# Will this change to a Trainium2 kernel pass its check?

The kernel runs 3 model parts in a row (gte, moonl, ernie) on the 8 cores of one Trainium2 chip. It is written with Tile and Bass and kept as a source tree under src/, which a build step joins into one file. The check builds it, runs it in the instruction-level simulator with the race detector on, and compares the outputs with a reference. The source before the change passes.

## The change

~~~diff
--- a/src/common/exchange.py
+++ b/src/common/exchange.py
@@ -1,12 +1,11 @@
 ALL = [list(range(8))]
-def send(tc, pieces, out):
-    with tc.collective(replica_groups=ALL, shared_outs=[out], sems=1) as cc:
-        total = 0
-        for dst, src, form, pattern in pieces:
-            total += cc.remote_dma_broadcast_einops(dst, src, remote_sem=cc.sems[0], **{form: pattern})
-        cc.wait_inc(cc.sems[0], total, acquire=[out])
-def gather(tc, out, mine):
-    send(tc, [(out, mine, "repeat", "R p f -> S p R f")], out)
-def scatter(tc, out, mine):
-    send(tc, [(out, mine, "rearrange", "R p S f -> S p R f")], out)
+def opened(tc, landing, sems):
+    return tc.collective(replica_groups=ALL, shared_outs=landing, sems=sems)
+def send(cc, sem, out, mine, form, pattern):
+    n = cc.remote_dma_broadcast_einops(out, mine, remote_sem=cc.sems[sem], **{form: pattern})
+    cc.wait_inc(cc.sems[sem], n, acquire=[out])
+def gather(cc, sem, out, mine):
+    send(cc, sem, out, mine, "repeat", "R p f -> S p R f")
+def scatter(cc, sem, out, mine):
+    send(cc, sem, out, mine, "rearrange", "R p S f -> S p R f")
 
--- a/src/moonl/plan.py
+++ b/src/moonl/plan.py
@@ -11,14 +11,14 @@
     p.up = a.at("w1", 22016, "moonl_up", [128, 8, 352])
     p.down = a.at("w1", 27648, "moonl_down", [128, 3, 1024])
     p.wo = a.at("w0", 0, "moonl_wo", [128, 8, 1024])
-    p.cs = a.at("act", 35840, "moonl_cs", [128, 2, 4, 16])
-    p.cs8 = a.at("act", 36096, "moonl_cs8", [128, 2, 4, 128])
-    p.cos = a.at("act", 38144, "moonl_cos", [128, 512])
-    p.sin = a.at("act", 39168, "moonl_sin", [128, 512])
-    p.own_cs = a.at("act", 40192, "moonl_own_cs", [64, 2, 16])
-    p.own_cs4 = a.at("act", 40256, "moonl_own_cs4", [64, 2, 64])
-    p.own_cos = a.at("act", 40512, "moonl_own_cos", [64, 64])
-    p.own_sin = a.at("act", 40640, "moonl_own_sin", [64, 64])
+    p.cs = a.at("act", 38400, "moonl_cs", [128, 2, 4, 16])
+    p.cs8 = a.at("act", 38656, "moonl_cs8", [128, 2, 4, 128])
+    p.cos = a.at("act", 40704, "moonl_cos", [128, 512])
+    p.sin = a.at("act", 41728, "moonl_sin", [128, 512])
+    p.own_cs = a.at("act", 42752, "moonl_own_cs", [64, 2, 16])
+    p.own_cs4 = a.at("act", 42816, "moonl_own_cs4", [64, 2, 64])
+    p.own_cos = a.at("act", 43072, "moonl_own_cos", [64, 64])
+    p.own_sin = a.at("act", 43200, "moonl_own_sin", [64, 64])
     p.sq = a.at("act", 22336, "moonl_sq", [128, 8, 64])
     p.r = a.at("act", 23360, "moonl_r", [128, 64], F32)
     p.h = a.at("act", 23616, "moonl_h", [128, 8, 64])
--- a/src/schedule.py
+++ b/src/schedule.py
@@ -25,8 +25,12 @@
 def run(tc, ins, outs):
     nc = tc.nc
     a, s = Arena(nc), sems.alloc(tc)
-    c, g = consts.place(a), gte_plan.place(a)
-    y0_dram = nc.dram_tensor("y0_gathered", [8, 80, 768], BF)
+    c, g, m, e = consts.place(a), gte_plan.place(a), moonl_plan.place(a), ernie_plan.place(a)
+    y0_dram, y1_dram = nc.dram_tensor("y0_gathered", [8, 80, 768], BF), nc.dram_tensor("y1_gathered", [8, 64, 1024], BF)
+    landing = [t[:] for t in (*g.mix, g.x1_all, g.y_all, y0_dram, m.h_all, m.lk_all, m.mix, m.h2_all, m.y_all, y1_dram, e.x_all, e.z_all, e.y_all)]
+    with tc.manual_schedule(), exchange.opened(tc, landing, 14) as cc:
+        program(tc, nc, ins, outs, cc, a, s, c, g, m, e, y0_dram, y1_dram)
+def program(tc, nc, ins, outs, cc, a, s, c, g, m, e, y0_dram, y1_dram):
     pid = nc.sync.partition_id()
     gte_rows.run(tc, nc, c, g, a, s, ins, nc.vector.partition_id())
     consts.build(nc, c)
@@ -34,59 +38,56 @@
     gte_mix.load_weights(nc, g, ins)
     gte_ffn.load_weights(nc, g, ins)
     gte_project.run(tc, nc, c, g, a, s)
+    moonl_load.load_weights(nc, m, ins)
+    moonl_load.load_ffn_weights(nc, m, ins)
+    ernie_load.load_angles(nc, e, ins)
     consts.vector_columns(nc, c, a.bank_bf(7))
     gte_attend.run(nc, c, g, a)
-    exchange.send(tc, [(g.mix[i][:], g.mix_send[i][:], "rearrange", "R p S i -> S p R i") for i in range(1)], g.mix[0][:])
-    exchange.send(tc, [(g.mix[1][:], g.mix_send[1][:], "rearrange", "R p S i -> S p R i")], g.mix[1][:])
+    for i in range(2):
+        exchange.scatter(cc, i, g.mix[i][:], g.mix_send[i][:])
     gte_mix.run(nc, c, g, a)
-    exchange.gather(tc, g.x1_all[:], g.x1[:].rearrange("p m r -> p (m r)"))
+    exchange.gather(cc, 2, g.x1_all[:], g.x1[:].rearrange("p m r -> p (m r)"))
+    moonl_load.load_mix_weights(nc, m, ins)
+    moonl_load.load_angles(nc, m, ins, pid)
     gte_ffn.run(nc, g, a)
-    exchange.scatter(tc, g.y_all[:], g.y_send[:])
-    gte_finish.run(nc, c, g, a)
-    gte_finish.rows(nc, c, g, a)
-    exchange.send(tc, [(y0_dram[:], g.y0_rows[:], "repeat", "R p f -> S R p f")], y0_dram[:])
-    gte_finish.store(nc, y0_dram, outs[0])
-    m = moonl_plan.place(a)
-    y1_dram = nc.dram_tensor("y1_gathered", [8, 64, 1024], BF)
-    moonl_load.load_angles(nc, m, ins, pid)
-    moonl_load.load_weights(nc, m, ins)
-    moonl_load.load_mix_weights(nc, m, ins)
-    moonl_load.load_ffn_weights(nc, m, ins)
+    exchange.scatter(cc, 3, g.y_all[:], g.y_send[:])
     moonl_load.pack(nc, m)
     moonl_load.spread_angles(nc, m)
     moonl_load.turn_angles(nc, c, m, a)
     nc.gpsimd.memset(m.lk[:], 0.0)
+    gte_finish.run(nc, c, g, a)
     moonl_enter.normed(nc, c, m, a, g.y0)
-    exchange.gather(tc, m.h_all[:], m.h[:].rearrange("p k i -> p (k i)"))
+    exchange.gather(cc, 4, m.h_all[:], m.h[:].rearrange("p k i -> p (k i)"))
     moonl_enter.latents(nc, c, m, a)
-    exchange.send(tc, [(m.lk_all[:].rearrange("p k (r i) -> p k r i", r=8), m.lk[:], "repeat", "R p k i -> S p k R i")], m.lk_all[:])
+    exchange.send(cc, 5, m.lk_all[:].rearrange("p k (r i) -> p k r i", r=8), m.lk[:], "repeat", "R p k i -> S p k R i")
+    gte_finish.rows(nc, c, g, a)
+    exchange.send(cc, 6, y0_dram[:], g.y0_rows[:], "repeat", "R p f -> S R p f")
+    ernie_load.load_weights(nc, e, ins)
+    ernie_load.load_ffn_weights(nc, e, ins)
     moonl_project.run(nc, m, a)
     moonl_attend.run(nc, c, m, a)
-    exchange.scatter(tc, m.mix[:], m.mix_send[:])
-    moonl_mix.run(nc, c, m, a, g.y0)
-    exchange.gather(tc, m.h2_all[:], m.h2[:].rearrange("p k i -> p (k i)"))
-    moonl_ffn.run(nc, m, a)
-    exchange.scatter(tc, m.y_all[:], m.y_send[:])
-    moonl_finish.run(nc, c, m, a)
-    moonl_finish.rows(nc, c, m, a)
-    exchange.send(tc, [(y1_dram[:], m.y1_rows[:], "repeat", "R p f -> S R p f")], y1_dram[:])
-    nc.sync.dma_start(out=outs[1][:].rearrange("(r p) f -> r p f", r=8), in_=y1_dram[:])
-    e = ernie_plan.place(a)
-    ernie_load.load_angles(nc, e, ins)
-    ernie_load.load_weights(nc, e, ins)
-    ernie_load.load_ffn_weights(nc, e, ins)
+    exchange.scatter(cc, 7, m.mix[:], m.mix_send[:])
+    gte_finish.store(nc, y0_dram, outs[0])
     ernie_load.load_values(nc, e, ins)
     ernie_load.build_turn(nc, c, e, a.bank_bf(7))
+    moonl_mix.run(nc, c, m, a, g.y0)
+    exchange.gather(cc, 8, m.h2_all[:], m.h2[:].rearrange("p k i -> p (k i)"))
+    moonl_ffn.run(nc, m, a)
+    exchange.scatter(cc, 9, m.y_all[:], m.y_send[:])
     ernie_load.turn_keys(nc, c, e, a, ins)
+    moonl_finish.run(nc, c, m, a)
     ernie_enter.slices(nc, e, m.y1)
-    exchange.scatter(tc, e.x_all[:], e.x_send[:])
+    exchange.scatter(cc, 10, e.x_all[:], e.x_send[:])
+    moonl_finish.rows(nc, c, m, a)
     ernie_enter.normed(nc, c, e, a)
     ernie_enter.project(nc, c, e, a)
+    exchange.send(cc, 11, y1_dram[:], m.y1_rows[:], "repeat", "R p f -> S R p f")
     ernie_attend.run(nc, c, e, a)
     ernie_mix.part(nc, c, e, a)
-    exchange.gather(tc, e.z_all[:], e.z_part[:])
+    exchange.gather(cc, 12, e.z_all[:], e.z_part[:])
+    nc.sync.dma_start(out=outs[1][:].rearrange("(r p) f -> r p f", r=8), in_=y1_dram[:])
     ernie_mix.normed(nc, c, e, a)
     ernie_ffn.run(nc, e, a)
-    exchange.gather(tc, e.y_all[:], e.y_part[:])
+    exchange.gather(cc, 13, e.y_all[:], e.y_part[:])
     ernie_finish.run(nc, c, e, a, outs[2])
 
~~~

## Review

The change moves fourteen exchanges into one collective under a manual schedule, shifts eight moonl angle tiles upward in "act", and interleaves the three models. What does src/common/arena.py say about how memory is placed?

~~~text
$ grep -rnE . src/common/arena.py
1:from concourse import mybir
2:BF, F32 = mybir.dt.bfloat16, mybir.dt.float32
3:REGIONS = {
4:    "const": (0, 4096),
5:    "w0": (4096, 38912),
6:    "w1": (43008, 33792),
7:    "w2": (76800, 18432),
8:    "kv": (95232, 42240),
9:    "rx": (137472, 28928),
10:    "act": (166400, 45312),
11:}
12:SIZE = 211712
13:class Arena:
14:    def __init__(self, nc):
15:        slab = nc.alloc_sbuf_tensor("arena", [128, SIZE], mybir.dt.uint8)
16:        self.nc, self.base = nc, nc.lookup_mloc(slab).addr
17:        self.pair = [nc.alloc_psum_tensor(f"pair{i}", [128, 1024], F32) for i in range(4)]
18:    def at(self, region, offset, name, shape, dtype=BF):
19:        start, size = REGIONS[region]
20:        bytes_ = mybir.dt.size(dtype)
21:        for n in shape[1:]:
22:            bytes_ *= n
23:        assert offset % 32 == 0 and offset + bytes_ <= size, (region, name, offset, bytes_)
24:        return self.nc.alloc_sbuf_tensor_at(name, shape, dtype, offset=self.base + start + offset)
25:    def bank(self, i):
26:        return self.pair[i // 2][:, 512 * (i % 2) : 512 * (i % 2) + 512]
27:    def bank_bf(self, i):
28:        return self.bank(i).bitcast(BF)
~~~

The arena lines show seven fixed regions of one slab, tiles placed by hand at offsets, with "act" 45312 bytes long and four PSUM pairs. Which tiles does the gte plan put in each region?

~~~text
$ grep -rnE . src/gte/plan.py
1:from types import SimpleNamespace
2:from src.common.arena import BF, F32
3:def place(a):
4:    p = SimpleNamespace()
5:    p.wq = a.at("w0", 0, "gte_wq", [128, 6, 384])
6:    p.wk = a.at("w0", 4608, "gte_wk", [128, 6, 384])
7:    p.wv = a.at("w0", 9216, "gte_wv", [128, 6, 192])
8:    p.wo_a = a.at("w0", 11520, "gte_wo_a", [128, 4, 768])
9:    p.wo_b = a.at("w0", 17664, "gte_wo_b", [64, 4, 768])
10:    p.gate = a.at("w0", 23808, "gte_gate", [128, 6, 384])
11:    p.up = a.at("w0", 28416, "gte_up", [128, 6, 384])
12:    p.down = a.at("w0", 33024, "gte_down", [128, 3, 768])
13:    p.rows = a.at("kv", 0, "gte_rows", [128, 5, 768])
14:    p.cs = a.at("kv", 7680, "gte_cs", [128, 2, 5, 32])
15:    p.cs4 = a.at("kv", 8320, "gte_cs4", [128, 2, 5, 128])
16:    p.xt = a.at("kv", 10880, "gte_xt", [128, 6, 640])
17:    p.xq = a.at("kv", 18560, "gte_xq", [128, 6, 320])
18:    p.cst = a.at("kv", 22400, "gte_cst", [128, 2, 640])
19:    p.csq = a.at("kv", 24960, "gte_csq", [128, 2, 320])
20:    p.qt = a.at("kv", 26240, "gte_qt", [128, 2, 320])
21:    p.kt = a.at("kv", 27520, "gte_kt", [128, 2, 640])
22:    p.va = a.at("kv", 30080, "gte_va", [128, 5, 3, 128])
23:    p.t = [a.at("kv", 33920 + 1280 * i, f"gte_t{i}", [128, 320], F32) for i in range(4)]
24:    p.brow = a.at("kv", 39040, "gte_brow", [1, 2, 384])
25:    p.bv = a.at("kv", 40576, "gte_bv", [1, 192])
26:    p.bcol = a.at("kv", 40960, "gte_bcol", [128, 6], F32)
27:    p.xown = a.at("kv", 40992, "gte_xown", [128, 6, 80])
28:    p.pt = [a.at("act", 3200 * i, f"gte_pt{i}", [128, 5, 320]) for i in range(3)]
29:    p.diag = [a.at("act", 17792 + 640 * i, f"gte_diag{i}", [128, 320]) for i in range(3)]
30:    p.negm = a.at("act", 19712, "gte_negm", [128, 16], F32)
31:    p.rec = a.at("act", 19776, "gte_rec", [64, 320], F32)
32:    p.mix_send = [a.at("act", 21056, "gte_mix_send0", [128, 8, 40]), a.at("act", 21696, "gte_mix_send1", [64, 8, 40])]
33:    p.mix = [a.at("rx", 27648, "gte_mix0", [128, 8, 40]), a.at("rx", 28288, "gte_mix1", [64, 8, 40])]
34:    p.zb = a.at("act", 22336, "gte_zb", [128, 6, 80])
35:    p.c = a.at("act", 23296, "gte_c", [128, 6, 80], F32)
36:    p.sq = a.at("act", 25216, "gte_sq", [128, 6, 80])
37:    p.r = a.at("act", 26176, "gte_r", [128, 80], F32)
38:    p.n = a.at("act", 26496, "gte_n", [128, 6, 80], F32)
39:    p.x1 = a.at("act", 28416, "gte_x1", [128, 6, 80])
40:    p.y0 = a.at("act", 29376, "gte_y0", [128, 6, 80])
(47 lines in all)
~~~

The arena grep gave the regions but not the tiles of the moonl model. Where does src/moonl/plan.py put each tile before the change?

~~~text
$ cat -n src/moonl/plan.py | sed -n '1,48p'
1	from types import SimpleNamespace
2	from src.common.arena import BF, F32
3	def place(a):
4	    p = SimpleNamespace()
5	    p.wq = a.at("w1", 0, "moonl_wq", [128, 8, 192])
6	    p.wq4 = a.at("w1", 3072, "moonl_wq4", [128, 8, 256])
7	    p.wkv = a.at("w1", 7168, "moonl_wkv", [128, 8, 320])
8	    p.lift = a.at("w1", 12288, "moonl_lift", [128, 2, 256])
9	    p.lift4 = a.at("w1", 13312, "moonl_lift4", [128, 2, 256])
10	    p.gate = a.at("w1", 16384, "moonl_gate", [128, 8, 352])
11	    p.up = a.at("w1", 22016, "moonl_up", [128, 8, 352])
12	    p.down = a.at("w1", 27648, "moonl_down", [128, 3, 1024])
13	    p.wo = a.at("w0", 0, "moonl_wo", [128, 8, 1024])
14	    p.cs = a.at("act", 35840, "moonl_cs", [128, 2, 4, 16])
15	    p.cs8 = a.at("act", 36096, "moonl_cs8", [128, 2, 4, 128])
16	    p.cos = a.at("act", 38144, "moonl_cos", [128, 512])
17	    p.sin = a.at("act", 39168, "moonl_sin", [128, 512])
18	    p.own_cs = a.at("act", 40192, "moonl_own_cs", [64, 2, 16])
19	    p.own_cs4 = a.at("act", 40256, "moonl_own_cs4", [64, 2, 64])
20	    p.own_cos = a.at("act", 40512, "moonl_own_cos", [64, 64])
21	    p.own_sin = a.at("act", 40640, "moonl_own_sin", [64, 64])
22	    p.sq = a.at("act", 22336, "moonl_sq", [128, 8, 64])
23	    p.r = a.at("act", 23360, "moonl_r", [128, 64], F32)
24	    p.h = a.at("act", 23616, "moonl_h", [128, 8, 64])
25	    p.lk = a.at("act", 24640, "moonl_lk", [128, 3, 64])
26	    p.kt_own = [a.at("act", 25024 + 256 * i, f"moonl_kt_own{i}", [32, 64], F32) for i in range(2)]
27	    p.h_all = a.at("rx", 16384, "moonl_h_all", [128, 8, 512])
28	    p.lk_all = a.at("rx", 24576, "moonl_lk_all", [128, 3, 512])
29	    p.qt = [a.at("act", 1024 * h, f"moonl_qt{h}", [96, 512]) for h in range(2)]
30	    p.kt = [a.at("act", 2048 + 1024 * h, f"moonl_kt{h}", [96, 512]) for h in range(2)]
31	    p.t = [a.at("act", 4096 + 2048 * i, f"moonl_t{i}", [64, 512], F32) for i in range(2)]
32	    p.va = a.at("act", 8192, "moonl_va", [128, 4, 2, 128])
33	    p.pt = [a.at("act", 10240 + 2560 * h, f"moonl_pt{h}", [128, 1280]) for h in range(2)]
34	    p.diag = [a.at("act", 15360 + 1024 * h, f"moonl_diag{h}", [128, 512]) for h in range(2)]
35	    p.negm = a.at("act", 17408, "moonl_negm", [128, 8], F32)
36	    p.rec = a.at("act", 17440, "moonl_rec", [64, 512], F32)
37	    p.mix_send = a.at("act", 19488, "moonl_mix_send", [128, 8, 64])
38	    p.mix = a.at("rx", 27648, "moonl_mix", [128, 8, 64])
39	    p.z = a.at("act", 25536, "moonl_z", [128, 8, 64], F32)
40	    p.h2 = a.at("act", 27584, "moonl_h2", [128, 8, 64])
41	    p.h2_all = a.at("rx", 0, "moonl_h2_all", [128, 8, 512])
42	    p.act = [a.at("act", 28608 + 2048 * i, f"moonl_act{i}", [128, 512], F32) for i in range(2)]
43	    p.hid = a.at("act", 32704, "moonl_hid", [128, 3, 512])
44	    p.y_send = a.at("act", 0, "moonl_y_send", [128, 8, 512])
45	    p.y_all = a.at("rx", 8192, "moonl_y_all", [128, 8, 512])
46	    p.y1 = a.at("act", 20512, "moonl_y1", [128, 8, 64])
47	    p.y1_rows = a.at("act", 40768, "moonl_y1_rows", [64, 1024])
48	    return p
~~~

The arena grep gave the regions but not the tiles of the ernie model. Where does src/ernie/plan.py put each tile?

~~~text
$ cat -n src/ernie/plan.py | sed -n '1,46p'
1	from types import SimpleNamespace
2	from src.common.arena import BF, F32
3	def place(a):
4	    p = SimpleNamespace()
5	    p.wq = a.at("w0", 16384, "ernie_wq", [128, 8, 1024])
6	    p.wk = a.at("w0", 32768, "ernie_wk", [128, 8, 128])
7	    p.wv = a.at("w0", 34816, "ernie_wv", [128, 8, 128])
8	    p.wo = a.at("w1", 0, "ernie_wo", [128, 8, 1024])
9	    p.gate = a.at("w2", 0, "ernie_gate", [128, 8, 384])
10	    p.up = a.at("w2", 6144, "ernie_up", [128, 8, 384])
11	    p.down = a.at("w2", 12288, "ernie_down", [128, 3, 1024])
12	    p.v = a.at("kv", 0, "ernie_v", [128, 6, 11, 128])
13	    p.kt = a.at("kv", 16896, "ernie_kt", [128, 6, 1408])
14	    p.k = [a.at("kv", 33792 + 2816 * i, f"ernie_k{i}", [128, 11, 128]) for i in range(3)]
15	    p.x_send = a.at("act", 8192, "ernie_x_send", [128, 8, 48])
16	    p.x_all = a.at("rx", 16384, "ernie_x_all", [128, 8, 48])
17	    p.sq = a.at("act", 8960, "ernie_sq", [128, 8, 24])
18	    p.r = a.at("act", 9344, "ernie_r", [128, 24], F32)
19	    p.h = a.at("act", 9440, "ernie_h", [128, 8, 6])
20	    p.qk = a.at("act", 9536, "ernie_qk", [128, 54])
21	    p.qkr = a.at("act", 9664, "ernie_qkr", [128, 54])
22	    p.vn = a.at("act", 9792, "ernie_vn", [128, 6], F32)
23	    p.top = a.at("act", 9824, "ernie_top", [128, 48])
24	    p.negm = a.at("act", 9920, "ernie_negm", [48, 1], F32)
25	    p.diag = a.at("act", 9952, "ernie_diag", [48, 48])
26	    p.pt = a.at("act", 10048, "ernie_pt", [128, 6, 11, 8])
27	    p.pn = a.at("act", 11104, "ernie_pn", [128, 48], F32)
28	    p.tot = a.at("act", 11296, "ernie_tot", [128, 48], F32)
29	    p.o = a.at("act", 11488, "ernie_o", [128, 48], F32)
30	    p.mix = a.at("act", 11680, "ernie_mix", [128, 48])
31	    p.z_part = a.at("act", 11776, "ernie_z_part", [128, 48], F32)
32	    p.z_all = a.at("rx", 17408, "ernie_z_all", [128, 8, 48], F32)
33	    p.z = a.at("act", 11968, "ernie_z", [128, 8, 24], F32)
34	    p.h2 = a.at("act", 12736, "ernie_h2", [128, 8, 24])
35	    p.act = a.at("act", 13120, "ernie_act", [128, 72], F32)
36	    p.hid = a.at("act", 13408, "ernie_hid", [128, 3, 24])
37	    p.y_part = a.at("act", 13568, "ernie_y_part", [128, 192], F32)
38	    p.y_all = a.at("rx", 19456, "ernie_y_all", [128, 8, 192], F32)
39	    p.y = a.at("act", 14336, "ernie_y", [128, 192], F32)
40	    p.y2 = a.at("act", 15104, "ernie_y2", [128, 8, 24])
41	    p.y2_rows = a.at("act", 42816, "ernie_y2_rows", [24, 1024])
42	    p.cs = a.at("const", 2720, "ernie_cs", [2, 64])
43	    p.cs2 = a.at("const", 2848, "ernie_cs2", [2, 128])
44	    p.cols = a.at("const", 3104, "ernie_cols", [128, 2], F32)
45	    p.turn_a = a.at("const", 3136, "ernie_turn_a", [128, 128])
46	    return p
~~~

Hazards named: reused rx landings, send sources overwritten early, aliased act tiles. memset(m.lk) at act 24640 to 25024 now precedes gte_finish.run while gte_c spans 23296 to 25216: does gte_finish write gte_c?

~~~text
$ grep -rnE . src/gte/finish.py
1:from src.common import consts, norm
2:from src.gte.mix import scratch
3:def run(nc, c, p, a):
4:    flat = a.bank(0)[:, 0:480]
5:    for r in range(8):
6:        nc.tensor.matmul(flat, c.ident[:], p.y_all[:, r, :], start=r == 0, stop=False)
7:    nc.tensor.matmul(flat, c.ident[:], p.x1[:].rearrange("p m r -> p (m r)"), start=False, stop=True)
8:    z = flat.rearrange("p (m r) -> p m r", m=6)
9:    stat = [a.bank(1)[:, 0:80], a.bank(2)[:, 0:80]]
10:    norm.layer_norm(nc, c, z, scratch(p), consts.columns(c, "gte_g_m"), consts.columns(c, "gte_b_m"), c.eps_gte[:], stat, p.y0[:])
11:def rows(nc, c, p, a):
12:    bank = a.bank_bf(3)
13:    for m in range(6):
14:        nc.tensor.transpose(bank[0:80, 128 * m : 128 * m + 128], p.y0[:, m, :], c.ident[:])
15:    nc.vector.tensor_copy(p.y0_rows[:], bank[0:80, 0:768])
16:def store(nc, gathered, out):
17:    nc.sync.dma_start(out=out[128:640, :].rearrange("(s i) d -> s i d", s=8), in_=gathered[:, 0:64, :])
18:    nc.sync.dma_start(out=out[0:128, :].rearrange("(s i) d -> s i d", s=8), in_=gathered[:, 64:80, :])
~~~

Which parts of moonl_lk does src/moonl/enter.py write after the memset?

~~~text
$ grep -rnE . src/moonl/enter.py
1:from concourse import mybir
2:from src.common import consts, norm
3:from src.moonl.config import FOLD
4:OP, ACT = mybir.AluOpType, mybir.ActivationFunctionType
5:def rows_of(y0):
6:    return y0[:, :, 0:64]
7:def normed(nc, c, p, a, y0):
8:    x = rows_of(y0)
9:    nc.scalar.activation(p.sq[:, 0:6, :], x, ACT.Square)
10:    norm.rms_scale(nc, c, p.sq, FOLD, c.eps_wide[:], a.bank(4)[:, 0:64], p.r[:])
11:    gain = consts.columns(c, "moonl_g_a")
12:    norm.rms_apply(nc, x, gain, p.r[:], p.h, FOLD)
13:def latents(nc, c, p, a):
14:    down = a.bank(5)[:, 0:192].rearrange("p (m r) -> p m r", m=3)
15:    for m, (lo, hi) in enumerate(((0, 128), (128, 256), (256, 320))):
16:        for k in range(8):
17:            nc.tensor.matmul(down[0 : hi - lo, m, :], p.wkv[:, k, lo:hi], p.h[:, k, :], start=k == 0, stop=k == 7)
18:    nc.scalar.activation(p.sq[:, 0:2, :], down[:, 0:2, :], ACT.Square)
19:    norm.rms_scale(nc, c, p.sq, (0, 1), c.eps_latent[:], a.bank(4)[:, 0:64], p.r[:])
20:    norm.rms_apply(nc, down, consts.columns(c, "moonl_g_c"), p.r[:], p.lk, (0, 1))
21:    nc.vector.tensor_tensor(p.kt_own[0][:], down[0:32, 2, :], p.own_cos[0:32, :], OP.mult)
22:    nc.vector.tensor_tensor(p.kt_own[1][:], down[32:64, 2, :], p.own_sin[32:64, :], OP.mult)
23:    nc.vector.tensor_tensor(p.lk[0:32, 2, :], p.kt_own[0][:], p.kt_own[1][:], OP.add)
~~~

Which scratch tiles does the shared norm write, and on which engines?

~~~text
$ grep -rnE . src/common/norm.py
1:from concourse import mybir
2:OP, ACT = mybir.AluOpType, mybir.ActivationFunctionType
3:def sum_features(nc, c, out, squares, order):
4:    for i, chunk in enumerate(order):
5:        nc.tensor.matmul(out, c.ones[:], squares[:, chunk, :], start=i == 0, stop=i == len(order) - 1)
6:def over_chunks(ap, chunks):
7:    return ap.unsqueeze(1).broadcast_to([ap.shape[0], chunks, ap.shape[1]])
8:def layer_norm(nc, c, z, t, gain, bias, eps, stat, out):
9:    n, rows = z.shape[1], z.shape[2]
10:    width = 128 * n
11:    nc.scalar.copy(t.zb, z)
12:    nc.vector.tensor_copy(t.n, z)
13:    sum_features(nc, c, stat[0], t.zb, range(n))
14:    nc.vector.scalar_tensor_tensor(t.c, over_chunks(stat[0], n), -1.0 / width, t.n, OP.mult, OP.add)
15:    nc.scalar.activation(t.sq, t.c, ACT.Square)
16:    sum_features(nc, c, stat[1], t.sq, range(n))
17:    rsqrt(nc, t.r, stat[1], eps)
18:    nc.vector.tensor_tensor(t.n, t.c, over_chunks(t.r, n), OP.mult)
19:    for i in range(n):
20:        nc.vector.tensor_scalar(out[:, i, :], t.n[:, i, :], gain[:, i : i + 1], bias[:, i : i + 1], OP.mult, OP.add)
21:def rsqrt(nc, out, total, eps):
22:    nc.scalar.activation(out, total, ACT.Ln, bias=eps)
23:    nc.scalar.activation(out, out, ACT.Exp, scale=-0.5)
24:def rms_scale(nc, c, squares, order, eps, stat, r):
25:    sum_features(nc, c, stat, squares, order)
26:    rsqrt(nc, r, stat, eps)
27:def rms_apply(nc, z, gain, r, out, order):
28:    for i, chunk in enumerate(order):
29:        nc.vector.scalar_tensor_tensor(out[:, i, :], z[:, chunk, :], gain[:, i : i + 1], r, OP.mult, OP.mult)
~~~

layer_norm writes t.c on the vector engine (norm.py line 14) and enter.py rewrites moonl_lk chunks 0 and 1 and rows 0 to 31 of chunk 2, so rows 32 to 127 of chunk 2 rest on the memset. Who reads moonl_lk_all in src/moonl/project.py, and with which weights?

~~~text
$ grep -rnE . src/moonl/project.py
1:from concourse import mybir
2:OP = mybir.AluOpType
3:def queries(nc, p, a):
4:    h = p.h_all[:].rearrange("p r (k i) -> p r k i", k=8)
5:    plain, turned = a.bank(0), a.bank(1)
6:    for m, out in enumerate((plain, turned)):
7:        for k in range(8):
8:            nc.tensor.matmul(out, p.wq4[:, k, 128 * m : 128 * m + 128], h[:, :, k, :], start=k == 0, stop=k == 7)
9:    for head in range(2):
10:        nc.scalar.copy(p.qt[head][0:64, :], plain[64 * head : 64 * head + 64])
11:    nc.vector.tensor_tensor(p.t[0][:], turned[0:64], p.cos[0:64, :], OP.mult)
12:    nc.vector.tensor_tensor(p.t[1][:], turned[64:128], p.sin[64:128, :], OP.mult)
13:    for head in range(2):
14:        half = slice(32 * head, 32 * head + 32)
15:        nc.vector.tensor_tensor(p.qt[head][64:96, :], p.t[0][half, :], p.t[1][half, :], OP.add)
16:def keys(nc, p, a):
17:    lat = p.lk_all
18:    out = a.bank(2)
19:    for k in range(2):
20:        nc.tensor.matmul(out, p.lift4[:, k, 0:128], lat[:, k, :], start=k == 0, stop=k == 1)
21:    for head in range(2):
22:        nc.scalar.copy(p.kt[head][0:64, :], out[64 * head : 64 * head + 64])
23:        nc.vector.tensor_copy(p.kt[head][64:96, :], lat[0:32, 2, :])
24:def values(nc, p, a):
25:    bank = a.bank(3).rearrange("p (j n) -> p j n", j=4)
26:    for j in range(4):
27:        for k in range(2):
28:            nc.tensor.matmul(bank[:, j, :], p.lk_all[:, k, 128 * j : 128 * j + 128], p.lift4[:, k, 128:256], start=k == 0, stop=k == 1)
29:    nc.scalar.copy(p.va[:, :, :, 0:64], bank.rearrange("p j (h e) -> p j h e", h=2))
30:def run(nc, p, a):
31:    nc.gpsimd.memset(p.va[:, :, :, 64:128], 1.0)
32:    queries(nc, p, a)
33:    keys(nc, p, a)
34:    values(nc, p, a)
~~~

What does scratch in src/gte/mix.py hand to layer_norm as t.c and the others?

~~~text
$ grep -rnE . src/gte/mix.py
1:from types import SimpleNamespace
2:from src.common import consts, norm
3:def load_weights(nc, p, ins):
4:    by_group = ins["gte_w_o"][:].rearrange("(g f) n -> f g n", g=4)
5:    nc.sync.dma_start(out=p.wo_a[:], in_=by_group[0:128])
6:    nc.sync.dma_start(out=p.wo_b[:], in_=by_group[128:192])
7:def scratch(p):
8:    return SimpleNamespace(zb=p.zb[:], c=p.c[:], sq=p.sq[:], r=p.r[:], n=p.n[:])
9:def run(nc, c, p, a):
10:    z = a.bank(2)[:, 0:480].rearrange("p (m r) -> p m r", m=6)
11:    nc.tensor.matmul(a.bank(2)[:, 0:480], c.ident[:], p.xown[:].rearrange("p k i -> p (k i)"), start=True, stop=False, skip_group_check=True)
12:    for m in range(6):
13:        cols = slice(128 * m, 128 * m + 128)
14:        for g in range(4):
15:            nc.tensor.matmul(z[:, m, :], p.wo_a[:, g, cols], p.mix[0][:, 2 * g : 2 * g + 2, :], start=False, stop=False, skip_group_check=True)
16:            nc.tensor.matmul(z[:, m, :], p.wo_b[:, g, cols], p.mix[1][:, 2 * g : 2 * g + 2, :], start=False, stop=g == 3, skip_group_check=True)
17:    stat = [a.bank(3)[:, 0:80], a.bank(4)[:, 0:80]]
18:    norm.layer_norm(nc, c, z, scratch(p), consts.columns(c, "gte_g_a"), consts.columns(c, "gte_b_a"), c.eps_gte[:], stat, p.x1[:])
~~~

project.py lines 20, 23 and 28 read moonl_lk_all only in chunks 0 and 1 and in rows 0 to 31 of chunk 2, but the send at src/schedule.py passes moonl_lk whole. ernie loads now precede moonl_project: do load_weights or load_ffn_weights write ernie_wo, which shares w1 with moonl_wq4?

~~~text
$ grep -rnE . src/ernie/load.py
1:from concourse import mybir
2:OP = mybir.AluOpType
3:def load_angles(nc, p, ins):
4:    nc.sync.dma_start(out=p.cs[0:1, :], in_=ins["ernie_cos"][:])
5:    nc.sync.dma_start(out=p.cs[1:2, :], in_=ins["ernie_sin"][:])
6:def build_turn(nc, c, p, bank_bf):
7:    pairs = p.cs2[:].rearrange("p (i two) -> p i two", two=2)
8:    for side in range(2):
9:        nc.gpsimd.tensor_copy(pairs[:, :, side], p.cs[:])
10:    nc.tensor.transpose(bank_bf[:, 0:2], p.cs2[:], c.ident[0:2, 0:2])
11:    nc.vector.tensor_copy(p.cols[:], bank_bf[:, 0:2])
12:    nc.gpsimd.tensor_scalar(p.turn_a[:], c.swap_signed[:], p.cols[:, 1:2], None, OP.mult)
13:    nc.gpsimd.tensor_scalar(c.turn[:], c.ident[:], p.cols[:, 0:1], None, OP.mult)
14:    nc.gpsimd.tensor_tensor(c.turn[:], c.turn[:], p.turn_a[:], OP.add)
15:def load_weights(nc, p, ins):
16:    for w, name in ((p.wq, "q"), (p.wk, "k"), (p.wv, "v"), (p.wo, "o")):
17:        nc.sync.dma_start(out=w[:], in_=ins["ernie_w_" + name][:].rearrange("(c p) n -> p c n", p=128))
18:def load_ffn_weights(nc, p, ins):
19:    for w, name in ((p.gate, "gate"), (p.up, "up"), (p.down, "down")):
20:        nc.sync.dma_start(out=w[:], in_=ins["ernie_w_" + name][:].rearrange("(c p) n -> p c n", p=128))
21:def load_values(nc, p, ins):
22:    for u in range(6):
23:        nc.sync.dma_start(out=p.v[:, u], in_=ins["ernie_v_past"][u, 0].rearrange("(p j) e -> p j e", p=128))
24:def turn_keys(nc, c, p, a, ins):
25:    for u in range(6):
26:        k = p.k[u % 3]
27:        nc.sync.dma_start(out=k[:], in_=ins["ernie_k_past"][u, 0].rearrange("(p j) e -> p j e", p=128))
28:        both = a.pair[u % 2][:].bitcast(p.k[0].dtype)
29:        for j in range(11):
30:            nc.tensor.transpose(both[:, 128 * j : 128 * j + 128], k[:, j, :], c.ident[:])
31:        if u % 2:
32:            nc.scalar.copy(p.kt[:, u, :], both[:, 0:1408])
33:        else:
34:            nc.vector.tensor_copy(p.kt[:, u, :], both[:, 0:1408])
~~~

ernie/load.py line 16 loads ernie_wo, whose 16384 bytes at w1 0 cover moonl_wq4 and moonl_lift4, which project.py lines 8, 20 and 28 read after it; that is a firing overwrite. Which library lines decide whether a read of bytes another tensor wrote is reported?

~~~text
$ grep -rnE '(now|belongs to|owned by|last written by|overwritten by|claimed by) (another|other|a different|a later|a newer) ?tensor|stale (read|tensor|tile)|another tensor'"'"'s|other tensor'"'"'s|alloc_sbuf_tensor_at|StaleRead|stale_read' lib/concourse
(library or docs, not printed)
~~~

bass_interp_rust.pyi line 462 points to a simulator check for unwritten bytes or those of another tensor. Which reads does that check cover?

~~~text
$ cat -n lib/concourse/bass_interp_rust.pyi | sed -n '440,500p'
(library or docs, not printed)
~~~

bass_interp_rust.pyi lines 461 to 465 describe a switch, check_uninitialized_reads, on by default: while it is on, reading bytes that were never written, or that another tensor wrote last, raises. Which outcome does the check report for the changed kernel?

## Verdict

1. The change runs everything inside one collective under a manual schedule, with fourteen slots, and loads later weights earlier.
2. Firing, w1: ernie_wo (ernie/plan.py line 8) fills w1 0 to 16384. moonl_wq4 starts at 3072 and moonl_lift4 at 13312. ernie_load.load_weights (ernie/load.py line 16) formerly ran after moonl finished; it now precedes moonl_project.run, whose matmuls (project.py lines 8, 20, 28) then read bytes written as ernie_wo.
3. Firing, act: memset of moonl_lk (24640 to 25024) formerly followed gte_finish.run; it now precedes it. layer_norm writes gte_c (23296 to 25216; norm.py line 14). enter.py lines 20 and 23 restore chunks 0, 1 and rows 0 to 31 of chunk 2; the send reads all of moonl_lk, so rows 32 to 127 belong to gte_c. project.py uses only rows 0 to 31 of that chunk.
4. Each exchange has its own slot, so no count mixes.
5. Open: rx landings reused, and send sources overwritten.
6. bass_interp_rust.pyi lines 461 to 465: with check_uninitialized_reads left on, as it is by default, reading bytes that another tensor wrote last raises. The moonl_lk send likely meets this first.

Forecast: bad read.

## The check

~~~text
tile_stack_gte_moonl_ernie.py: 34 modules, 1034 lines
E   concourse.bass_interp.WorkerFailure: Worker process crashed during simulation: 1 (exit code 1), 2 (exit code 1), 3 (exit code 1), 4 (exit code 1), 5 (exit code 1), 6 (exit code 1), 7 (exit code 1), 8 (exit code 1)
E   Worker 1 raised RuntimeError: Attempt to read data for sbuf tensor timed_kernel/moonl_lk_179 (id: 92) accessed memory that's potentially conflicting with
E     - timed_kernel/gte_c_146 (debug: Some(OpDebugInfo(OpDebugInfoData { op_name: None, tensorizer_id: None, filename: Some("tile_stack_gte_moonl_ernie.py"), lineno: Some(27), bass_funcname: Some("common_arena__Arena.at"), kernel_name: Some("test_tile_stack_gte_moonl_ernie:timed_kernel"), 
E    [len(self.mem_ids) = 164]
E   caused by RuntimeError: in instruction I-1052: OpDebugInfo(OpDebugInfoData { op_name: None, tensorizer_id: None, filename: Some("tile_stack_gte_moonl_ernie.py"), lineno: Some(93), bass_funcname: Some("common_exchange__send"), kernel_name: Some("test_tile_stack_gte_moonl_ernie:timed_kernel"), 
E   (The other workers' errors are in this exception's `raised`, and on stderr.)
1 failed
~~~

## Finding the cause

The check stopped at the send on a read of moonl_lk beside gte_c, which fits the memset of moonl_lk now standing ahead of gte_finish.run. A patch may uncover the open hazards, for instance gte_y0_rows overwritten by moonl_act. How does tile.py protect a send source without local_sem?

~~~text
$ grep -rnE 'source.*(overwrit|read)|read_sem|acquire_for_writing|overwrit.*source' lib/concourse/tile.py
(library or docs, not printed)
~~~

The docstring of the collective context starts above tile.py line 640: what does it say of the protection of sources and of waits on the send?

~~~text
$ cat -n lib/concourse/tile.py | sed -n '600,642p'
(library or docs, not printed)
~~~

src/ now holds the changed kernel. Which lines of src/schedule.py hold the memset, gte_finish.run, the ernie loads and the moonl_project call, and where do they stand?

~~~text
$ grep -rnE 'memset|gte_finish|ernie_load|moonl_project|exchange\.|moonl_ffn|moonl_mix|moonl_enter' src/schedule.py
7:from src.ernie import load as ernie_load
12:from src.gte import finish as gte_finish
18:from src.moonl import enter as moonl_enter
19:from src.moonl import ffn as moonl_ffn
22:from src.moonl import mix as moonl_mix
24:from src.moonl import project as moonl_project
31:    with tc.manual_schedule(), exchange.opened(tc, landing, 14) as cc:
43:    ernie_load.load_angles(nc, e, ins)
47:        exchange.scatter(cc, i, g.mix[i][:], g.mix_send[i][:])
49:    exchange.gather(cc, 2, g.x1_all[:], g.x1[:].rearrange("p m r -> p (m r)"))
53:    exchange.scatter(cc, 3, g.y_all[:], g.y_send[:])
57:    nc.gpsimd.memset(m.lk[:], 0.0)
58:    gte_finish.run(nc, c, g, a)
59:    moonl_enter.normed(nc, c, m, a, g.y0)
60:    exchange.gather(cc, 4, m.h_all[:], m.h[:].rearrange("p k i -> p (k i)"))
61:    moonl_enter.latents(nc, c, m, a)
62:    exchange.send(cc, 5, m.lk_all[:].rearrange("p k (r i) -> p k r i", r=8), m.lk[:], "repeat", "R p k i -> S p k R i")
63:    gte_finish.rows(nc, c, g, a)
64:    exchange.send(cc, 6, y0_dram[:], g.y0_rows[:], "repeat", "R p f -> S R p f")
65:    ernie_load.load_weights(nc, e, ins)
66:    ernie_load.load_ffn_weights(nc, e, ins)
67:    moonl_project.run(nc, m, a)
69:    exchange.scatter(cc, 7, m.mix[:], m.mix_send[:])
70:    gte_finish.store(nc, y0_dram, outs[0])
71:    ernie_load.load_values(nc, e, ins)
72:    ernie_load.build_turn(nc, c, e, a.bank_bf(7))
73:    moonl_mix.run(nc, c, m, a, g.y0)
74:    exchange.gather(cc, 8, m.h2_all[:], m.h2[:].rearrange("p k i -> p (k i)"))
75:    moonl_ffn.run(nc, m, a)
76:    exchange.scatter(cc, 9, m.y_all[:], m.y_send[:])
77:    ernie_load.turn_keys(nc, c, e, a, ins)
80:    exchange.scatter(cc, 10, e.x_all[:], e.x_send[:])
84:    exchange.send(cc, 11, y1_dram[:], m.y1_rows[:], "repeat", "R p f -> S R p f")
87:    exchange.gather(cc, 12, e.z_all[:], e.z_part[:])
91:    exchange.gather(cc, 13, e.y_all[:], e.y_part[:])
~~~

tile.py lines 632 to 636 say that, where a send has no local_sem, Tile itself picks the semaphore that marks its DMAs as complete, out of a small set, and that sends sharing one follow each other, each waiting for the send before it; the open source question is likely covered. schedule.py lines 57, 58, 65 and 67 hold both misplaced steps. Does the kernel pass once each one stands behind the last user of its bytes?

The message names a read of moonl_lk that meets bytes of gte_c in the send, as exchange 5 reads moonl_lk whole. schedule.py line 57 clears moonl_lk (act 24640 to 25024) before gte_finish.run on line 58, whose layer_norm writes gte_c (act 23296 to 25216, norm.py line 14). enter.py lines 20 and 23 rewrite chunks 0 and 1 and rows 0 to 31 of chunk 2, so rows 32 to 127 of chunk 2 still belong to gte_c. The change set this off by moving gte_finish.run below the memset. The same kind of fault waits behind it: line 65 loads ernie_wo over moonl_wq4 and moonl_lift4 (w1 3072 and 13312) before line 67 reads them. The patch reorders both pairs.

~~~diff
--- a/src/schedule.py
+++ b/src/schedule.py
@@ -54,17 +54,17 @@
     moonl_load.pack(nc, m)
     moonl_load.spread_angles(nc, m)
     moonl_load.turn_angles(nc, c, m, a)
+    gte_finish.run(nc, c, g, a)
     nc.gpsimd.memset(m.lk[:], 0.0)
-    gte_finish.run(nc, c, g, a)
     moonl_enter.normed(nc, c, m, a, g.y0)
     exchange.gather(cc, 4, m.h_all[:], m.h[:].rearrange("p k i -> p (k i)"))
     moonl_enter.latents(nc, c, m, a)
     exchange.send(cc, 5, m.lk_all[:].rearrange("p k (r i) -> p k r i", r=8), m.lk[:], "repeat", "R p k i -> S p k R i")
     gte_finish.rows(nc, c, g, a)
     exchange.send(cc, 6, y0_dram[:], g.y0_rows[:], "repeat", "R p f -> S R p f")
-    ernie_load.load_weights(nc, e, ins)
     ernie_load.load_ffn_weights(nc, e, ins)
     moonl_project.run(nc, m, a)
+    ernie_load.load_weights(nc, e, ins)
     moonl_attend.run(nc, c, m, a)
     exchange.scatter(cc, 7, m.mix[:], m.mix_send[:])
     gte_finish.store(nc, y0_dram, outs[0])
~~~

The check likely passes: moonl_lk is cleared after the last access to gte_c, and ernie_wo arrives after the last read of moonl_wq4 and moonl_lift4. The remaining doubt is the reuse of rx landings under one entry barrier, where a race report is possible but less likely.

~~~text
tile_stack_gte_moonl_ernie.py: 34 modules, 1034 lines
Relative error of output 0 in the simulator: 3.593e-03
Relative error of output 1 in the simulator: 6.306e-03
Relative error of output 2 in the simulator: 8.143e-03
1 passed
~~~

The fix was run again with one part left out at a time (lines of the changed kernel):
- src/schedule.py:57: needed; without it: E   concourse.bass_interp.WorkerFailure: Worker process crashed during simulation: 1 (exit code 1), 2 (exit code 1), 3 (exit code 1), 4 (exit code 1), 5 (exit code 1), 6 (exit code 1), 7 (exit code 1)
- src/schedule.py:58: needed; without it: E   concourse.bass_interp.WorkerFailure: Worker process crashed during simulation: 1 (exit code 1), 2 (exit code 1), 3 (exit code 1), 4 (exit code 1), 5 (exit code 1), 6 (exit code 1), 7 (exit code 1)
- src/schedule.py:65: needed; without it: E   concourse.bass_interp.WorkerFailure: Worker process crashed during simulation: 1 (exit code 1), 2 (exit code 1), 3 (exit code 1), 4 (exit code 1), 5 (exit code 1), 6 (exit code 1), 7 (exit code 1)
- src/schedule.py:68: needed; without it: E   concourse.bass_interp.WorkerFailure: Worker process crashed during simulation: 1 (exit code 1), 2 (exit code 1), 3 (exit code 1), 5 (exit code 1), 6 (exit code 1), 7 (exit code 1), 8 (exit code 1)

## Why

In the changed src/schedule.py the memset of moonl_lk (act 24640 to 25024) precedes gte_finish.run, whose layer_norm writes gte_c (act 23296 to 25216). enter.py then rewrites moonl_lk except rows 32 to 127 of chunk 2, yet exchange 5 sends it whole; the check stopped in that send, naming moonl_lk and gte_c. The change also loads ernie_wo over moonl_wq4 and moonl_lift4 in w1 before moonl_project.run reads them. The patch swapped both pairs and the check passed. With line 58 or line 65 kept beside its moved copy, workers crashed, but the printed messages name no tile.

In the source before the change and in the version that passed, moonl_lk was cleared after gte_finish.run and ernie_wo was loaded after moonl_project.run; the version with both pairs the other way round failed.

Read before the verdict: src/moonl/plan.py:1-48, src/ernie/plan.py:1-46, lib/concourse/bass_interp_rust.pyi:440-500.
